# Will this change to a Trainium2 kernel pass its check?

The kernel runs 3 model parts in a row (starcoder3, gmlpb, pe) on the 8 cores of one Trainium2 chip. It is written with Tile and Bass and kept as a source tree under src/, which a build step joins into one file. The check builds it, runs it in the instruction-level simulator with the race detector on, and compares the outputs with a reference. The source before the change passes.

## The change

~~~diff
--- a/src/common/exchange.py
+++ b/src/common/exchange.py
@@ -32,18 +32,20 @@
         return self._send(name, out, in_, after, sizes, repeat=pattern)
     def scatter(self, name, out, in_, pattern, after=(), **sizes):
         return self._send(name, out, in_, after, sizes, rearrange=pattern)
-    def to_root(self, name, out_of, in_, after=()):
-        return self._direct(name, lambda rank: [(0, out_of(rank), in_)], 16, ROOT_TOTAL, after)
+    def to_root(self, name, parts_of, after=()):
+        n = len(parts_of(0))
+        return self._direct(name, lambda rank: [(0, out, in_) for out, in_ in parts_of(rank)], 16 * n, ROOT_TOTAL * n, after, True)
     def to_group(self, name, parts_of, after=()):
         near = lambda rank: [(4 * (rank // 4) + r, out, in_) for out, in_ in parts_of(rank) for r in range(4)]
         n = 16 * len(near(0))
-        return self._direct(name, near, n, n, after)
-    def _direct(self, name, sends_of, most, total, after):
+        return self._direct(name, near, n, n, after, False)
+    def _direct(self, name, sends_of, most, total, after, to_root):
         arrived = Count(self.tc, "x_" + name)
         i, lane = self._lane()
-        self.pool.wait(*after)
         local, arrivals = {}, [0] * 8
         for arm in self.pool.e.switch_core_id():
+            for count, n in after:
+                self.pool.e.wait_ge(count.sem, n)
             rank, base = arm.logical % 8, arm.logical - arm.logical % 8
             engines = 0
             for to, out, in_ in sends_of(rank):
@@ -56,7 +58,7 @@
             local[rank] = engines
             if engines < most:
                 self.pool.e.nop().then_inc(lane.sem, most - engines)
-            if total == ROOT_TOTAL and rank:
+            if to_root and rank:
                 self.pool.e.nop().then_inc(arrived.sem, total)
         assert all(a == total or not a for a in arrivals), arrivals
         self.last[i] = self.read = lane.expect(most)
--- a/src/pe/mlp.py
+++ b/src/pe/mlp.py
@@ -43,12 +43,12 @@
     bias = (s.c["ones"][96:97, :48], s.rows_c[96:97, :], s.m["ebd"])
     b, ps, mark = fold_halves(s, s.egot, range(TILES), 512, [s.m["egot", 0], s.m["egot", 1]], ring, bias)
     dve.wait(mark, s.m["els_m"], s.m["ex2s"], *s.m["down_over"])
-    out = s.all2[:, :].rearrange("(i s p) f -> s i p f", s=8, p=16)
     for j in range(2):
         js = slice(512 * j, 512 * j + 512)
         m = dve.mark(dve.e.tensor_tensor(s.y2[:, js], ps[64 * j : 64 * j + 48, :], s.elm[:, js], ALU.mult))
         dve.wait(m)
         marks.append(dve.mark(dve.e.tensor_tensor(s.y2[:, js], s.y2[:, js], s.ex2s.rearrange("p R f -> p (R f)")[:, js], ALU.add)))
     ring.give(b, m)
-    s.m["all2"] = s.exchange.to_root("y2", lambda rank: out[rank], s.y2, marks)
+    rows = lambda rank: [(s.all2[16 * rank : 16 * rank + 16, i], s.y2[16 * i : 16 * i + 16, :]) for i in range(TILES)]
+    s.m["all2"] = s.exchange.to_root("y2", rows, marks)
 
--- a/src/pe/plan.py
+++ b/src/pe/plan.py
@@ -23,7 +23,7 @@
     s.epart, s.egot, s.y2 = b.take("epart", [128, TILES, D]), b.take("egot", [128, TILES, D]), b.take("y2", [48, D])
     s.elm = region(s, "E", 28672).take("elm", [48, D])
     s.ebo = region(s, "F", 24 * 1024 + 1536).take("ebo", [1, 128])
-    s.all2 = s.nc.dram_tensor("all2", [T, D], s.y2.dtype)
+    s.all2 = region(s, "E").take("all2", [128, TILES, D])
     s.out1 = s.nc.dram_tensor("out1", [512, 512], s.y2.dtype)
     g = region(s, "G", 2304, 4864)
     s.ecos, s.esin = g.take("ecos", [128, T]), g.take("esin", [128, T])
--- a/src/schedule.py
+++ b/src/schedule.py
@@ -50,11 +50,11 @@
 def finish(s, done):
     s.pool.wait(*s.exchange.last)
     s.pool.mark(s.pool.e.nop())
-    shown = {"all2": s.all2, "out1": s.out1, **{("all0", r): t for r, t in enumerate(s.all0)}}
+    shown = {"all2": s.all2, "out1": s.out1[:, :], **{("all0", r): t[:, :] for r, t in enumerate(s.all0)}}
     for key, t in shown.items():
         count, n = s.m[key]
-        done[count.sem, n] = [t[:, :]]
-    rest = [t[:] for t in s.arena.placed]
+        done[count.sem, n] = [t]
+    rest = [t[:] for t in s.arena.placed if t.name.rsplit("/", 1)[-1].rsplit("_", 1)[0] != "all2"]
     for e in (s.pe, s.act, s.dve, s.pool):
         done[e.sem, e.n] = []
     done[s.act.sem, s.act.n] = rest + [b[:] for b in s.arena.banks]
@@ -63,5 +63,5 @@
         nc.sync.dma_start(out=outs[0][:, f * 512 : (f + n) * 512], in_=s.all0[r][:, :])
         if r == 0:
             nc.sync.dma_start(out=outs[1], in_=s.out1[:, :])
-    nc.sync.dma_start(out=outs[2], in_=s.all2[:, :])
+    nc.sync.dma_start(out=outs[2].rearrange("(i p) f -> p i f", p=128), in_=s.all2)
 
--- a/src/star/down.py
+++ b/src/star/down.py
@@ -65,6 +65,6 @@
 def send_rows(s, r):
     f, w = ROWS[r]
     out = s.all0[r][:, :].rearrange("(i s p) f -> s i p f", s=8, p=16)
-    ready = [s.m["y0", j] for j in range(f, f + w)]
-    s.m["all0", r] = s.exchange.to_root(f"y0_{r}", lambda rank: out[rank], s.y0[:, f * 512 : (f + w) * 512], ready)
+    ready = [m for j in range(f, f + w) for m in s.m["y0", j]]
+    s.m["all0", r] = s.exchange.to_root(f"y0_{r}", lambda rank: [(out[rank], s.y0[:, f * 512 : (f + w) * 512])], ready)
 
--- a/src/star/order.py
+++ b/src/star/order.py
@@ -54,7 +54,7 @@
         if k == 16:
             s.m["tables"] = rope.tables(s, s.raw_tables, s.m["tables_raw"], 5, 64, True, s.wide, s.turn_ring, (s.cos, s.sin))
     out.load(s, s.pid["sp"])
-    up.load(s, 0, 12, [])
+    up.load(s)
     s.m["rows_gone"] = [(s.dve, s.dve.n), (s.pe, s.pe.n)]
     first.gain(s, 1, s.dve)
     qkv.send_kv(s, 0, *accs[3], B(3))
@@ -66,7 +66,6 @@
     qkv.send_kv(s, 1, *next(qkv.block(s, 1, None, accs)), accs)
     for part in qkv.block(s, 1, 0, accs):
         pass
-    up.load(s, 12, 24, [s.m["kv_all", 0], s.m["kv_all", 1]])
     qkv.evacuate(s, 1, 0, *part, accs)
     qkv.rotate(s, 1, 0, s.flip_ring)
     qkv.receive_kv(s, 0)
--- a/src/star/up.py
+++ b/src/star/up.py
@@ -6,8 +6,8 @@
     s.wu = region(s, "A").take("wu", [128, 24, 768])
     q = region(s, "G", s.q_byte)
     s.hid = q.take("hid", [128, 6, T])
-def load(s, first, last, after):
-    s.m["wu"] = [*s.m.get("wu", []), *s.stream.slices(s.wu[:, first:last], rows(s.ins[N + "w_up"])[:, first:last], 4, after)]
+def load(s):
+    s.m["wu"] = s.stream.slices(s.wu, rows(s.ins[N + "w_up"]), 4)
 def block(s, c, m, ring):
     f, n = CHUNKS[c]
     t0, w = f * 128, n * 128
~~~

## Review

The change touches exchange.py, mlp.py, plan.py, schedule.py, down.py, order.py and up.py. How do _send, _direct, lane and after lists in src/common/exchange.py work before the change?

~~~text
$ cat -n src/common/exchange.py | sed -n '1,80p'
1	from concourse.replica_groups import CoreAddress, get_dma_mask_from_physical, logical_to_physical_core_id
2	from src.common.clock import Count
3	ALL = [list(range(8))]
4	LANES = 6
5	ROOT_TOTAL = 96
6	class Exchange:
7	    def __init__(self, tc, pool):
8	        self.tc, self.pool, self.n = tc, pool, 0
9	        self.lanes = [Count(tc, f"sent{i}") for i in range(LANES)]
10	        self.last = [None] * LANES
11	    def _lane(self):
12	        i = self.n % LANES
13	        self.n += 1
14	        self.pool.wait(self.last[i])
15	        return i, self.lanes[i]
16	    def _send(self, name, out, in_, after, sizes, **form):
17	        arrived = Count(self.tc, "x_" + name)
18	        barrier = {} if self.n else dict(bir_kernel_barrier=ALL)
19	        i, lane = self._lane()
20	        self.pool.wait(*after)
21	        self.pool.e.remote_dma_broadcast_einops(out, in_, arrived.sem, lane.sem, sizes=sizes or None, **form, **barrier)
22	        self.last[i] = self.read = lane.expect(self.pool.e.remote_dma_broadcast_local_sem_inc)
23	        return arrived.expect(16)
24	    def signal(self, name, after=()):
25	        arrived = Count(self.tc, "x_" + name)
26	        i, lane = self._lane()
27	        self.pool.wait(*after)
28	        ins = self.pool.e.remote_sem_update_broadcast(arrived.sem, lane.sem).ins
29	        self.last[i] = lane.expect(ins.local_sem_inc())
30	        return arrived.expect(ins.remote_sem_inc())
31	    def gather(self, name, out, in_, pattern, after=(), **sizes):
32	        return self._send(name, out, in_, after, sizes, repeat=pattern)
33	    def scatter(self, name, out, in_, pattern, after=(), **sizes):
34	        return self._send(name, out, in_, after, sizes, rearrange=pattern)
35	    def to_root(self, name, out_of, in_, after=()):
36	        return self._direct(name, lambda rank: [(0, out_of(rank), in_)], 16, ROOT_TOTAL, after)
37	    def to_group(self, name, parts_of, after=()):
38	        near = lambda rank: [(4 * (rank // 4) + r, out, in_) for out, in_ in parts_of(rank) for r in range(4)]
39	        n = 16 * len(near(0))
40	        return self._direct(name, near, n, n, after)
41	    def _direct(self, name, sends_of, most, total, after):
42	        arrived = Count(self.tc, "x_" + name)
43	        i, lane = self._lane()
44	        self.pool.wait(*after)
45	        local, arrivals = {}, [0] * 8
46	        for arm in self.pool.e.switch_core_id():
47	            rank, base = arm.logical % 8, arm.logical - arm.logical % 8
48	            engines = 0
49	            for to, out, in_ in sends_of(rank):
50	                phys = logical_to_physical_core_id(base + to, arm.node_id_4)
51	                peer, mask = CoreAddress.from_physical(phys), get_dma_mask_from_physical(arm.pa.phys, phys)
52	                self.pool.e.remote_dma(out, in_, arrived.sem, lane.sem, peer.pnc, peer.rid, mask)
53	                engines += mask.bit_count()
54	                if rank not in local:
55	                    arrivals[to] += mask.bit_count()
56	            local[rank] = engines
57	            if engines < most:
58	                self.pool.e.nop().then_inc(lane.sem, most - engines)
59	            if total == ROOT_TOTAL and rank:
60	                self.pool.e.nop().then_inc(arrived.sem, total)
61	        assert all(a == total or not a for a in arrivals), arrivals
62	        self.last[i] = self.read = lane.expect(most)
63	        return arrived.expect(total)
~~~

Lines 44 and 20 show that after goes through pool.wait before the remote write; for line 44 the change issues raw wait_ge inside each arm of switch_core_id instead. Open hazards so far: lost or unflattened waits, and counts of 96 times n. How does src/common/clock.py implement Count.expect, wait and mark, and which entries does wait skip or flatten?

~~~text
$ cat -n src/common/clock.py | sed -n '1,80p'
1	class Count:
2	    def __init__(self, tc, name):
3	        self.name, self.sem, self.n = name, tc.alloc_semaphore(name), 0
4	    def add(self, ins, by=1):
5	        ins.then_inc(self.sem, by)
6	        return self.expect(by)
7	    def expect(self, by):
8	        self.n += by
9	        return (self, self.n)
10	class Clock(Count):
11	    def __init__(self, tc, engine, name):
12	        super().__init__(tc, name)
13	        self.e, self.seen = engine, {}
14	    def wait(self, *marks):
15	        for mark in marks:
16	            if mark is None:
17	                continue
18	            if isinstance(mark, list):
19	                self.wait(*mark)
20	                continue
21	            count, n = mark
22	            if self.seen.get(count.name, 0) < n:
23	                self.e.wait_ge(count.sem, n)
24	                self.seen[count.name] = n
25	    def mark(self, ins):
26	        return self.add(ins)
27	class Ring:
28	    def __init__(self, slots):
29	        self.slots, self.credit, self.n = slots, [[] for _ in slots], 0
30	    def take(self, clock):
31	        i, slot, marks = self.open()
32	        clock.wait(*marks)
33	        return i, slot
34	    def open(self):
35	        i = self.n % len(self.slots)
36	        self.n += 1
37	        marks, self.credit[i] = self.credit[i], None
38	        assert marks is not None, "the slot's last readers come later in the program"
39	        return i, self.slots[i], marks
40	    def give(self, i, *marks):
41	        self.credit[i] = [*(self.credit[i] or []), *marks]
~~~

clock.py lines 14 to 24 show Clock.wait skips None, flattens lists and drops marks already seen; the new loop unpacks pairs alone, so nested lists in after would break the build. The diff shows all2 in DRAM before the change; with it, all2 takes the start of region E. Hazard: a peer writing all2 on the root while the root still uses other tiles there. What do the tiles and readers in src/star/down.py show?

~~~text
$ cat -n src/star/down.py | sed -n '1,75p'
1	from src.common.fold import fold
2	from src.common.kit import ALU, rows
3	from src.common.plan import region
4	from src.star.config import N, CHUNKS, TILES, D
5	GROUPS = ((0, 1), (1, 2), (3, 3))
6	ROWS = ((0, 1), (1, 2), (3, 2), (5, 1))
7	def place(s):
8	    s.wd = region(s, "B").take("wd", [128, 6, D])
9	    e = region(s, "E")
10	    one = e.take("part1", [128, TILES, 1024])
11	    s.bd80 = region(s, "E").take("bd80", [80, D])
12	    s.part = [region(s, "E", 10240).take("part0", [128, TILES, 512]), one, e.take("part2", [128, TILES, 1536])]
13	    s.got = [region(s, "G", s.xown_byte).take("got0", [128, TILES, 512])]
14	    d = region(s, "D")
15	    s.got += [d.take(f"got{j}", [128, TILES, 512]) for j in range(1, 6)]
16	    s.y0 = region(s, "C").take("y0", [80, D])
17	    s.all0 = [s.nc.dram_tensor(f"all0_{r}", [640, 512 * n], s.y0.dtype) for r, (_, n) in enumerate(ROWS)]
18	def load(s, after):
19	    s.m["bd80"] = s.stream.load(s.bd80, s.ins[N + "b_down"].partition_broadcast(80), after)
20	    s.m["wd"] = s.stream.slices(s.wd, rows(s.ins[N + "w_down"]), 1)
21	def send_residual(s):
22	    s.m["x2s"] = s.exchange.scatter("x2", s.x2s, s.x2, "R (S p) i f -> S (i p) R f", [s.m["x2", t] for t in range(TILES)])
23	    s.m["residual_sent"] = s.exchange.read
24	def add_bias(s):
25	    x = s.x2s.rearrange("p R f -> p (R f)")
26	    s.dve.wait(s.m["x2s"], s.m["bd80"])
27	    s.m["x2b"] = s.dve.mark(s.dve.e.tensor_tensor(x, x, s.bd80, ALU.add))
28	def partial(s, j, t, ring, clock):
29	    pe = s.pe
30	    g = next(i for i, (f, n) in enumerate(GROUPS) if f <= j < f + n)
31	    at = 512 * (j - GROUPS[g][0])
32	    c = next(i for i, (f, n) in enumerate(CHUNKS) if f <= t < f + n)
33	    b, ps = ring.take(pe)
34	    pe.wait(s.m["hid", c])
35	    for k in range(6):
36	        pe.wait(s.m["wd"][k])
37	        last = pe.e.matmul(ps, lhsT=s.hid[:, k, t * 128 : (t + 1) * 128], rhs=s.wd[:, k, j * 512 : (j + 1) * 512], start=k == 0, stop=k == 5)
38	    done = pe.mark(last)
39	    over = (s.m["mixall_read"], s.m.get("x2b"), s.m["part_sent", 0] if g == 2 else None)
40	    clock.wait(done, *over)
41	    out = s.part[g][:, t, at : at + 512]
42	    mark = clock.mark(clock.e.copy(out, ps) if clock is s.act else clock.e.tensor_copy(out, ps))
43	    ring.give(b, mark)
44	    s.m.setdefault(("partial", g), {})[j, t] = mark
45	def send(s, j, t0=0, n=TILES, after=None):
46	    g, first = next((i, f) for i, (f, w) in enumerate(GROUPS) if f <= j < f + w)
47	    at = slice(512 * (j - first), 512 * (j - first) + 512)
48	    marks = [m for (jj, t), m in s.m["partial", g].items() if jj == j and t0 <= t < t0 + n]
49	    if (j, t0) == (0, 0):
50	        marks.append(s.exchange.signal("free", [s.m["residual_sent"], *s.m["h_read"]]))
51	    tiles = slice(t0, t0 + n)
52	    mark = s.exchange.scatter(f"dn{j}_{t0}", s.got[j][:, tiles], s.part[g][:, tiles, at], "R (S p) i f -> S (R p) i f", [*marks, after])
53	    s.m.setdefault(("got", j), []).append(mark)
54	    s.m.setdefault(("part_sent", g), []).append(s.exchange.read)
55	def own(s, j, tiles, ring, clock):
56	    js, first, rows = slice(j * 512, (j + 1) * 512), 16 * tiles[0], 16 * (tiles[-1] + 1)
57	    res = s.x2s.rearrange("p R f -> p (R f)")[:rows, js]
58	    b, ps, mark = fold(s, s.got[j], tiles, rows, s.m["got", j], ring, res, s.m["x2b"])
59	    clock.wait(mark)
60	    out, src = s.y0[first:rows, js], ps[first:]
61	    done = clock.mark(clock.e.copy(out, src) if clock is s.act else clock.e.tensor_copy(out, src))
62	    ring.give(b, done)
63	    s.m["folded", j] = mark
64	    s.m["y0", j] = [*s.m.get(("y0", j), []), done]
65	def send_rows(s, r):
66	    f, w = ROWS[r]
67	    out = s.all0[r][:, :].rearrange("(i s p) f -> s i p f", s=8, p=16)
68	    ready = [s.m["y0", j] for j in range(f, f + w)]
69	    s.m["all0", r] = s.exchange.to_root(f"y0_{r}", lambda rank: out[rank], s.y0[:, f * 512 : (f + w) * 512], ready)
~~~

down.py lines 10 to 12 show part1 and bd80 start region E too, and line 52 sends part1 to peers, so all2 on the root needs those sends done first. Line 64 shows y0 marks are lists, which the change flattens. What do the lines of src/pe/mlp.py order before the y2 send?

~~~text
$ cat -n src/pe/mlp.py | sed -n '1,60p'
1	from src.common.fold import fold_halves
2	from src.common.kit import ALU, ACT
3	from src.pe.config import N, T, D, TILES
4	def up(s, ring):
5	    pe, act, dve, blocks = s.pe, s.act, s.dve, []
6	    for m in range(4):
7	        b, ps = ring.take(pe)
8	        pe.wait(s.m["e", "w_up"], s.m["eh2"])
9	        for k in range(8):
10	            last = pe.e.matmul(ps[:, :T], lhsT=s.ew["w_up"][:, k, m * 128 : (m + 1) * 128], rhs=s.eh2[:, k], start=k == 0, stop=k == 7)
11	        blocks.append((b, ps[:, :T], pe.mark(last)))
12	    rstd, shift = s.espread[:, 0], s.espread[:, 1]
13	    dve.wait(*s.m["spread"], s.m["egw"])
14	    for m, (b, ps, done) in enumerate(blocks):
15	        i, tmp = s.etmp.take(dve)
16	        dve.wait(done)
17	        x = dve.mark(dve.e.tensor_tensor(tmp[:, 0], ps, rstd, ALU.mult))
18	        ring.give(b, x)
19	        dve.wait(x)
20	        x = dve.mark(dve.e.scalar_tensor_tensor(tmp[:, 1], shift, s.egw[:, m, 0:1], tmp[:, 0], ALU.mult, ALU.add))
21	        act.wait(x)
22	        mark = act.mark(act.e.activation(s.ehid[:, m], tmp[:, 1], ACT.Gelu_apprx_tanh, bias=s.egw[:, m, 1:2], scale=1.0))
23	        s.etmp.give(i, mark)
24	    s.m["ehid"] = mark
25	def down(s, ring):
26	    pe, marks = s.pe, []
27	    for j in range(2):
28	        for t in range(TILES):
29	            b, ps = ring.take(pe)
30	            pe.wait(s.m["e", "w_down"], s.m["ehid"])
31	            for k in range(4):
32	                last = pe.e.matmul(ps, lhsT=s.ehid[:, k, t * 128 : (t + 1) * 128], rhs=s.ew["w_down"][:, k, j * 512 : (j + 1) * 512], start=k == 0, stop=k == 3)
33	            done = pe.mark(last)
34	            clock = s.dve if t % 2 else s.act
35	            clock.wait(done, *s.m["down_over"])
36	            out = s.epart[:, t, j * 512 : (j + 1) * 512]
37	            mark = clock.mark(clock.e.copy(out, ps) if clock is s.act else clock.e.tensor_copy(out, ps))
38	            ring.give(b, mark)
39	            marks.append(mark)
40	        s.m["egot", j] = s.exchange.scatter(f"edn{j}", s.egot[:, :, j * 512 : (j + 1) * 512], s.epart[:, :, j * 512 : (j + 1) * 512], "R (S p) i f -> S (R p) i f", marks)
41	def own(s, ring):
42	    dve, marks = s.dve, []
43	    bias = (s.c["ones"][96:97, :48], s.rows_c[96:97, :], s.m["ebd"])
44	    b, ps, mark = fold_halves(s, s.egot, range(TILES), 512, [s.m["egot", 0], s.m["egot", 1]], ring, bias)
45	    dve.wait(mark, s.m["els_m"], s.m["ex2s"], *s.m["down_over"])
46	    out = s.all2[:, :].rearrange("(i s p) f -> s i p f", s=8, p=16)
47	    for j in range(2):
48	        js = slice(512 * j, 512 * j + 512)
49	        m = dve.mark(dve.e.tensor_tensor(s.y2[:, js], ps[64 * j : 64 * j + 48, :], s.elm[:, js], ALU.mult))
50	        dve.wait(m)
51	        marks.append(dve.mark(dve.e.tensor_tensor(s.y2[:, js], s.y2[:, js], s.ex2s.rearrange("p R f -> p (R f)")[:, js], ALU.add)))
52	    ring.give(b, m)
53	    s.m["all2"] = s.exchange.to_root("y2", lambda rank: out[rank], s.y2, marks)
~~~

mlp.py line 45 waits for the fold's mark, els_m, ex2s and the local down_over. Row order of all2 agrees between line 46 and the change. How does src/schedule.py place tiles, order the stages and run finish, where the change drops all2 from rest?

~~~text
$ cat -n src/schedule.py | sed -n '1,70p'
1	from contextlib import ExitStack
2	from src.common import consts, vectors
3	from src.common.banks import Banks
4	from src.common.kit import F32
5	from src.common.plan import region
6	from src.common.state import State
7	from src.gmlp import order as gmlp
8	from src.gmlp import plan as gplan
9	from src.pe import order as pe
10	from src.pe import plan as eplan
11	from src.star import attend, down, first, norm2, out, qkv, up
12	from src.star import order as star
13	def run(tc, ins, outs):
14	    with ExitStack() as stack:
15	        s = State(tc, ins, stack)
16	        s.banks = Banks(s.arena)
17	        nc = tc.nc
18	        s.pid = {n: e.partition_id() for n, e in (("sp", nc.sync), ("pool", nc.gpsimd), ("dve", nc.vector), ("act", nc.scalar))}
19	        place(s)
20	        done = {}
21	        with tc.tile_critical(name="all", done=done):
22	            star.front(s)
23	            star.back(s)
24	            gmlp.run(s)
25	            pe.run(s)
26	            finish(s, done)
27	        with tc.If(s.pid["sp"] == 0):
28	            store(tc.nc, s, outs)
29	def place(s):
30	    g = s.g = region(s, "G")
31	    consts.place(s, g)
32	    vectors.place(s, g)
33	    s.cos, s.sin = g.take("cos", [128, 640]), g.take("sin", [128, 640])
34	    s.comb = g.take("comb", [128, 144])
35	    s.eps, s.bq_scaled = g.take("eps", [128, 1], F32), g.take("bq_scaled", [128, 3], F32)
36	    s.ga, s.ba = g.take("ga", [128, 24]), g.take("ba", [128, 24])
37	    early = s.early = region(s, "B", 28 * 1024)
38	    s.wide = [early.take(f"wide{i}", [128, 5, 128]) for i in range(2)]
39	    s.raw_tables = [early.take(n + "_raw", [128, 5, 64]) for n in ("cos", "sin")]
40	    first.place(s)
41	    out.place(s)
42	    norm2.place(s)
43	    s.q_byte = g.at_ - g.first
44	    qkv.place(s)
45	    up.place(s)
46	    attend.place(s)
47	    down.place(s)
48	    gplan.place(s)
49	    eplan.place(s)
50	def finish(s, done):
51	    s.pool.wait(*s.exchange.last)
52	    s.pool.mark(s.pool.e.nop())
53	    shown = {"all2": s.all2, "out1": s.out1, **{("all0", r): t for r, t in enumerate(s.all0)}}
54	    for key, t in shown.items():
55	        count, n = s.m[key]
56	        done[count.sem, n] = [t[:, :]]
57	    rest = [t[:] for t in s.arena.placed]
58	    for e in (s.pe, s.act, s.dve, s.pool):
59	        done[e.sem, e.n] = []
60	    done[s.act.sem, s.act.n] = rest + [b[:] for b in s.arena.banks]
61	def store(nc, s, outs):
62	    for r, (f, n) in enumerate(down.ROWS):
63	        nc.sync.dma_start(out=outs[0][:, f * 512 : (f + n) * 512], in_=s.all0[r][:, :])
64	        if r == 0:
65	            nc.sync.dma_start(out=outs[1], in_=s.out1[:, :])
66	    nc.sync.dma_start(out=outs[2], in_=s.all2[:, :])
~~~

mlp.py lines 40 to 53 leave open which sends the root has completed before a peer writes all2. In what order does src/star/order.py, from line 80 on, issue the dn scatters?

~~~text
$ cat -n src/star/order.py | sed -n '80,159p'
80	        qkv.rotate(s, 1, j, s.flip_ring)
81	    qkv.receive_kv(s, 1)
82	    qkv.rotate(s, 1, None, s.flip_ring)
83	    qkv.turn_v(s, (3, 4), s.flip_ring)
84	    s.attention = units
85	def _small_loads(s):
86	    raw = Count(s.tc, "tables_raw")
87	    for t, n in ((s.ga, "g_a"), (s.ba, "b_a")):
88	        raw.add(s.act.e.dma_start(out=t, in_=s.ins[N + n].rearrange("(p k) -> p k", p=128)), 16)
89	    for t, n in zip(s.raw_tables, ("cos", "sin")):
90	        s.m["tables_raw"] = raw.add(s.act.e.dma_start(out=t, in_=s.ins[N + n].rearrange("(p t) w -> p t w", p=128)), 16)
91	def _units(s):
92	    for u in range(18):
93	        if u < 15:
94	            attend.scores(s, u, s.score_ring)
95	            attend.start(s, u, s.score_ring)
96	        if u >= 3 and u % 3 == 2:
97	            attend.product(s, (u - 5) // 3, s.mix_ring)
98	            attend.send(s, (u - 5) // 3)
99	        if 1 <= u < 16:
100	            attend.finish(s, u - 1)
101	        if 2 <= u < 17:
102	            attend.turn(s, u - 2, s.flip_ring)
103	        yield
104	def back(s):
105	    B = s.banks.ring
106	    wo = B(0, 1)
107	    for _ in range(5):
108	        next(s.attention)
109	    for t in range(5):
110	        for third, _ in enumerate(out.tile(s, t, wo)):
111	            next(s.attention, None)
112	            if t in (2, 3) and third == 0:
113	                norm2.turn(s, t - 2, s.flip_ring)
114	        norm2.send_stats(s, t)
115	        if t:
116	            norm2.normalise(s, t - 1)
117	    s.m["mixall_read"] = [(s.pe, s.pe.n)]
118	    attention_over = [(s.pe, s.pe.n), (s.dve, s.dve.n), (s.act, s.act.n), (s.pool, s.pool.n), *s.m["mix_read"]]
119	    ring = B(2, 3, 4)
120	    norm2.turn(s, 2, s.flip_ring)
121	    up.block(s, 0, 0, ring)
122	    norm2.turn(s, 3, s.flip_ring)
123	    norm2.normalise(s, 4)
124	    up.block(s, 0, 1, ring)
125	    up.block(s, 0, 2, ring)
126	    norm2.turn(s, 4, s.flip_ring)
127	    down.send_residual(s)
128	    for m in range(3, 6):
129	        up.block(s, 0, m, ring)
130	    down.load(s, [s.m["h2", 4], *s.m["mixall_read"], *(s.m["acc", 1, j] for j in range(3)), s.m["vT", 1], s.m["kv_read", 1]])
131	    gplan.load_first(s, attention_over)
132	    down.add_bias(s)
133	    s.down_ring = B(5, 6, 7, 0)
134	    for m in range(6):
135	        up.block(s, 1, m, ring)
136	        if m == 4:
137	            for t in range(2):
138	                down.partial(s, 0, t, s.down_ring, (s.dve, s.act)[t % 2])
139	            down.send(s, 0, 0, 2)
140	    up_over = [(s.pe, s.pe.n), (s.act, s.act.n)]
141	    for t in (2, 3):
142	        down.partial(s, 0, t, s.down_ring, (s.dve, s.act)[t % 2])
143	    down.send(s, 0, 2, 2)
144	    gplan.load_second(s, up_over, s.m["got", 0])
145	    eplan.load_early(s, up_over)
146	    s.bulk = iter([(0, 4)] + [(j, t) for j in range(1, 6) for t in range(5)])
147	    fill(s, 1)
148	    down.send(s, 0, 4, 1)
149	    fill(s, 2)
150	    down.own(s, 0, range(4), s.down_ring, s.act)
151	def fill(s, n):
152	    for _ in range(n):
153	        j, t = next(s.bulk, (None, None))
154	        if j is None:
155	            return
156	        down.partial(s, j, t, s.down_ring, s.act)
~~~

schedule.py line 51 has pool wait for the last send of each lane; lines 53 to 60 show done for all2. The remaining order lies in gmlp and pe. Which callers of to_group, to_root, down_over, send_rows and exchange forms exist, and in what shape is after given there?

~~~text
$ grep -rnE 'to_group|to_root|down_over|send_rows|exchange\.(scatter|gather|signal)|down\.send|exchange\.last' src
src/pe/mlp.py:35:            clock.wait(done, *s.m["down_over"])
src/pe/mlp.py:40:        s.m["egot", j] = s.exchange.scatter(f"edn{j}", s.egot[:, :, j * 512 : (j + 1) * 512], s.epart[:, :, j * 512 : (j + 1) * 512], "R (S p) i f -> S (R p) i f", marks)
src/pe/mlp.py:45:    dve.wait(mark, s.m["els_m"], s.m["ex2s"], *s.m["down_over"])
src/pe/mlp.py:53:    s.m["all2"] = s.exchange.to_root("y2", lambda rank: out[rank], s.y2, marks)
src/pe/order.py:14:        down.send(s, j, after=s.m["all1", 0])
src/pe/order.py:37:    s.m["down_over"] = [(s.pe, s.pe.n)]
src/pe/order.py:45:    down.send(s, 5)
src/pe/order.py:47:    down.send_rows(s, 1)
src/pe/order.py:53:    down.send_rows(s, 2)
src/pe/order.py:56:    down.send_rows(s, 3)
src/pe/attend.py:36:    s.m["emixall"] = s.exchange.gather("emix", s.emixall, s.emix, "R p t -> S p R t", [s.m["emix", h] for h in (0, 1)])
src/pe/out.py:25:    s.m["est"] = s.exchange.gather("est", s.egot_st, s.est, "R p i t -> S p R i t", [s.m["ex2", t] for t in range(TILES)])
src/pe/out.py:27:    s.m["ex2s"] = s.exchange.scatter("ex2", s.ex2s, s.ex2, "R (S p) i f -> S (i p) R f", [s.m["ex2", t] for t in range(TILES)])
src/pe/out.py:39:    s.m["eh2"] = s.exchange.gather("eh", s.eh2, s.ehown, "R p t -> S p R t", [mark])
src/schedule.py:51:    s.pool.wait(*s.exchange.last)
src/common/exchange.py:35:    def to_root(self, name, out_of, in_, after=()):
src/common/exchange.py:37:    def to_group(self, name, parts_of, after=()):
src/gmlp/order.py:32:            down.send_rows(s, 0)
src/gmlp/gate.py:30:    s.m["gate"] = s.exchange.scatter(f"gate{b}", s.gate, s.mixed, "R (S p) i f -> S (i p) R f", marks)
src/gmlp/gate.py:64:        s.m["all1", first] = s.exchange.gather(f"y1_{first}", out, in_, "R (i p) f -> S (R p) i f", [ready], p=16)
src/gmlp/enter.py:58:    s.m["sv"] = s.exchange.scatter(f"sv{b}", s.sv, v, "R (i p) (S f) -> S (R p) i f", [done], p=16)
src/star/down.py:22:    s.m["x2s"] = s.exchange.scatter("x2", s.x2s, s.x2, "R (S p) i f -> S (i p) R f", [s.m["x2", t] for t in range(TILES)])
src/star/down.py:50:        marks.append(s.exchange.signal("free", [s.m["residual_sent"], *s.m["h_read"]]))
src/star/down.py:52:    mark = s.exchange.scatter(f"dn{j}_{t0}", s.got[j][:, tiles], s.part[g][:, tiles, at], "R (S p) i f -> S (R p) i f", [*marks, after])
src/star/down.py:65:def send_rows(s, r):
src/star/down.py:69:    s.m["all0", r] = s.exchange.to_root(f"y0_{r}", lambda rank: out[rank], s.y0[:, f * 512 : (f + w) * 512], ready)
src/star/norm2.py:17:    s.m["stats", t] = s.exchange.gather(f"st{t}", s.norm_got[t], s.norm_st[:, t], "R p t -> S p R t", [s.m["x2", t]])
src/star/norm2.py:37:    s.m["h2", t] = s.exchange.gather(f"h{t}", s.h2[:, t], s.hown[t], "R p h t -> S p R h t", [mark])
src/star/order.py:127:    down.send_residual(s)
src/star/order.py:139:            down.send(s, 0, 0, 2)
src/star/order.py:143:    down.send(s, 0, 2, 2)
src/star/order.py:148:    down.send(s, 0, 4, 1)
src/star/attend.py:61:    s.m["mixall", t] = s.exchange.gather(f"mix{t}", s.mixall[t], s.mix[t], "R p h t -> S p R h t", [s.m["mix", t]])
src/star/qkv.py:62:    s.m["kv_all", p] = s.exchange.to_group(f"kv{p}", parts_of, [mark])
~~~

qkv.py line 62 gives to_group a list of one mark, and to_root has two callers, mlp.py line 53 and down.py line 69. The lines read so far leave open the order of the pool's sends from dn1 to y2. down_over is set at line 37 of src/pe/order.py. What stands between the dn scatters, edn scatters and the y2 send there?

~~~text
$ cat -n src/pe/order.py | sed -n '1,70p'
1	from src.common import consts
2	from src.pe import attend, enter, mlp, out, plan, qkv
3	from src.star import down
4	from src.star.order import fill
5	def run(s):
6	    B = s.banks.ring
7	    consts.build_late(s)
8	    qkv.tables(s, B(1, 2))
9	    fill(s, 3)
10	    enter.own_columns(s, s.pid["pool"])
11	    plan.store_y1(s)
12	    enter.normalise(s, [B(i) for i in (1, 2, 3, 4)])
13	    for j in (1, 2, 3, 4):
14	        down.send(s, j, after=s.m["all1", 0])
15	    big, small = B(1, 2), B(3, 4)
16	    sr, tr, mr = B(6, 7), B(3, 4), B(5)
17	    k, q = qkv.block(s, "w_k", big), qkv.block(s, "w_q", big)
18	    qkv.evacuate(s, "w_k", k, big, small)
19	    v = qkv.block(s, "w_v", big)
20	    qkv.evacuate(s, "w_q", q, big, small)
21	    qkv.evacuate(s, "w_v", v, big, small)
22	    for u in range(9):
23	        if u < 6:
24	            attend.scores(s, u, sr)
25	            attend.start(s, u, sr)
26	        if 1 <= u < 7:
27	            attend.finish(s, u - 1)
28	        if u == 1:
29	            qkv.turn_v(s, small)
30	            fill(s, 1)
31	        if u in (5, 8):
32	            attend.product(s, (u - 5) // 3, mr)
33	        if 2 <= u < 8:
34	            attend.turn(s, u - 2, tr)
35	    attend.send(s)
36	    fill(s, 99)
37	    s.m["down_over"] = [(s.pe, s.pe.n)]
38	    own = lambda j: down.own(s, j, range(5), B(0), s.act)
39	    own(1)
40	    out.weight_sums(s, B(4))
41	    for t in range(3):
42	        out.tile(s, t, B(1, 2))
43	    out.send_stats(s)
44	    out.send_x2(s, B(3))
45	    down.send(s, 5)
46	    own(2)
47	    down.send_rows(s, 1)
48	    own(3)
49	    out.statistics(s, [B(6), B(7)])
50	    mlp.up(s, B(1, 2, 3, 4))
51	    out.send_residual(s)
52	    own(4)
53	    down.send_rows(s, 2)
54	    mlp.down(s, B(4, 5, 6, 7))
55	    own(5)
56	    down.send_rows(s, 3)
57	    mlp.own(s, B(1, 2))
~~~

pe/order.py shows dn1 to dn4 (lines 13 and 14) issued before the edn scatters of line 54. Before the change, star/order.py line 69 loads rows 12 to 24 of wu after both kv_all marks, so a lost wait is a hazard. Which lines of src/star place tiles, and which of them lie in regions A and E?

~~~text
$ grep -rnE 'region\(|\.take\("|\.take\(f"|\.take\(n' src/star
src/star/down.py:8:    s.wd = region(s, "B").take("wd", [128, 6, D])
src/star/down.py:9:    e = region(s, "E")
src/star/down.py:10:    one = e.take("part1", [128, TILES, 1024])
src/star/down.py:11:    s.bd80 = region(s, "E").take("bd80", [80, D])
src/star/down.py:12:    s.part = [region(s, "E", 10240).take("part0", [128, TILES, 512]), one, e.take("part2", [128, TILES, 1536])]
src/star/down.py:13:    s.got = [region(s, "G", s.xown_byte).take("got0", [128, TILES, 512])]
src/star/down.py:14:    d = region(s, "D")
src/star/down.py:15:    s.got += [d.take(f"got{j}", [128, TILES, 512]) for j in range(1, 6)]
src/star/down.py:16:    s.y0 = region(s, "C").take("y0", [80, D])
src/star/first.py:7:    f, b, d = region(s, "F"), region(s, "B"), region(s, "D")
src/star/first.py:8:    s.x = Ring([f.take(f"xin{i}", [128, D]) for i in range(4)])
src/star/first.py:9:    s.wq = b.take("wq", [128, 24, 384])
src/star/first.py:10:    s.wk, s.wv = s.early.take("wk", [128, 24, 32]), s.early.take("wv", [128, 24, 32])
src/star/first.py:11:    s.hT = (d.take("hTa", [128, 24, 384]), d.take("hTb", [128, 24, 256]))
src/star/first.py:12:    s.ln_junk = region(s, "D", 18432).take("ln_junk", [128, D])
src/star/first.py:13:    s.gab = s.early.take("gab", [128, 2, 24], F32)
src/star/first.py:14:    s.ln_small = s.early.take("ln_small", [128, TILES, 44], F32)
src/star/norm2.py:9:    t = region(s, "G", 2304, 2304 + 2560)
src/star/norm2.py:10:    s.norm_st = t.take("norm_st", [128, TILES, 2], F32)
src/star/norm2.py:11:    s.norm_got = [t.take(f"norm_got{i}", [128, 8, 2], F32) for i in range(TILES)]
src/star/norm2.py:12:    s.norm_c = [t.take(f"norm_c{i}", [128, 7], F32) for i in range(TILES)]
src/star/norm2.py:13:    s.hn = Ring([t.take(f"hn{i}", [128, 384]) for i in range(2)])
src/star/norm2.py:14:    s.hown = [s.g.take(f"hown{i}", [128, 3, 128]) for i in range(TILES)]
src/star/norm2.py:15:    s.h2 = region(s, "D").take("h2", [128, TILES, 8, 3, 128])
src/star/up.py:6:    s.wu = region(s, "A").take("wu", [128, 24, 768])
src/star/up.py:7:    q = region(s, "G", s.q_byte)
src/star/up.py:8:    s.hid = q.take("hid", [128, 6, T])
src/star/attend.py:7:    f = region(s, "F")
src/star/attend.py:9:    s.pT = Ring([f.take(f"pT{i}", [128, 4, 3, 128]) for i in range(2)])
src/star/attend.py:10:    s.mix = [f.take(f"mix{t}", [128, 3, 128]) for t in range(TILES)]
src/star/attend.py:11:    e = region(s, "E")
src/star/attend.py:12:    s.mixall = [e.take(f"mixall{t}", [128, 8, 3, 128]) for t in range(TILES)]
src/star/qkv.py:10:    s.q, s.k, s.vT, s.v = (g.take(n, sh) for n, sh in (("q", [128, 3, T]), ("k", [128, T]), ("vT", [128, T]), ("v", [128, 5, 128])))
src/star/qkv.py:12:    s.rope_s = Ring([g.take(f"rope_s{i}", [128, 384]) for i in range(4)])
src/star/qkv.py:13:    s.rope_a, s.rope_b = (Ring([g.take(f"rope_{n}{i}", [128, 384]) for i in range(2)]) for n in "ab")
src/star/qkv.py:14:    s.x2s = region(s, "G", at).take("x2s", [80, 8, 384])
src/star/qkv.py:15:    c = region(s, "B", 18432)
src/star/qkv.py:16:    s.wkv_own = c.take("wkv_own", [128, 24, 64])
src/star/qkv.py:17:    s.kv_own = [c.take(f"kv_own{p}", [128, n // 2]) for p, (_, n) in enumerate(PASSES)]
src/star/qkv.py:18:    s.kv_all = [c.take(f"kv_all{p}", [128, 2, 2, n // 2]) for p, (_, n) in enumerate(PASSES)]
(47 lines in all)
~~~

Which lines of src/ hold the literal "E" or "A"?

~~~text
$ grep -rnE '"[AE]"|Region\(|arena\.(take|at|place)' src
src/pe/plan.py:7:    f, a, c, b = region(s, "F"), region(s, "A"), region(s, "C", 6144), region(s, "B")
src/pe/plan.py:24:    s.elm = region(s, "E", 28672).take("elm", [48, D])
src/pe/plan.py:33:    s.ewide = [r.take("ewide0", [128, TILES, 128]), region(s, "A", 30592).take("ewide1", [128, TILES, 128])]
src/pe/plan.py:36:    s.etmp = Ring([region(s, "A", 3072 * i).take(f"etmp{i}", [128, 2, T], F32) for i in range(2)])
src/pe/plan.py:37:    s.espread = region(s, "A", 17408).take("espread", [128, 2, T], F32)
src/pe/plan.py:39:    s.ehilo, s.erows = q.take("ehilo", [128, TILES, 2, 2]), region(s, "A", 14336).take("erows", [2, 2, T])
src/schedule.py:57:    rest = [t[:] for t in s.arena.placed]
src/common/arena.py:28:        t = self.arena.at(name, self.at_, shape, dtype)
src/common/plan.py:5:    "A": (30, 66),
src/common/plan.py:9:    "E": (150, 180),
src/common/plan.py:14:    return Region(s.arena, a * KB + first, a * KB + last if last else b * KB)
src/gmlp/plan.py:5:    f, c, a = region(s, "F"), region(s, "C", 6144), region(s, "A")
src/star/down.py:9:    e = region(s, "E")
src/star/down.py:11:    s.bd80 = region(s, "E").take("bd80", [80, D])
src/star/down.py:12:    s.part = [region(s, "E", 10240).take("part0", [128, TILES, 512]), one, e.take("part2", [128, TILES, 1536])]
src/star/up.py:6:    s.wu = region(s, "A").take("wu", [128, 24, 768])
src/star/attend.py:11:    e = region(s, "E")
~~~

The literal "A" stands in common/plan.py, pe/plan.py, gmlp/plan.py and up.py, so wu rows 12 to 24 meet later tiles alone. The grep also pointed to src/common/arena.py line 28. How are tiles aliased and named there, and how is placed filled, which the name filter in finish and the overlaps depend on?

~~~text
$ cat -n src/common/arena.py | sed -n '1,60p'
1	from src.common.kit import BF, F32, KB
2	SBUF_BYTES = 206 * KB
3	WIDTH = {BF: 2, F32: 4}
4	class Arena:
5	    def __init__(self, nc, stack):
6	        self.nc, self.placed, self.names = nc, [], set()
7	        self.start = (nc.sbuf_base + 31) // 32 * 32
8	        self.slab = stack.enter_context(nc.sbuf_tensor("slab", [128, SBUF_BYTES // 2], BF))
9	        assert nc.sbuf_base >= self.start + SBUF_BYTES
10	        self.banks = [stack.enter_context(nc.psum_tensor(f"bank{i}", [128, 512], F32)) for i in range(8)]
11	    def at(self, name, byte, shape, dtype=BF):
12	        n = WIDTH[dtype]
13	        for s in shape[1:]:
14	            n *= s
15	        assert byte % 32 == 0 and byte + n <= SBUF_BYTES, (name, byte, n)
16	        assert name not in self.names, name
17	        self.names.add(name)
18	        t = self.nc.alloc_sbuf_tensor_at(name, list(shape), dtype, offset=self.start + byte)
19	        self.placed.append(t)
20	        return t[tuple(slice(None) for _ in shape)]
21	class Region:
22	    def __init__(self, arena, first, last):
23	        self.arena, self.first, self.last, self.at_ = arena, first, last, first
24	    def take(self, name, shape, dtype=BF):
25	        n = WIDTH[dtype]
26	        for s in shape[1:]:
27	            n *= s
28	        t = self.arena.at(name, self.at_, shape, dtype)
29	        self.at_ += (n + 31) // 32 * 32
30	        assert self.at_ <= self.last, (name, self.at_, self.last)
31	        return t
32	    def reset(self):
33	        self.at_ = self.first
~~~

arena.py lines 18 and 19 show overlaid tiles at fixed offsets. Among what was not opened are src/common/stream.py, src/common/fold.py, the body of src/star/qkv.py and the exact place of the ex2 and eh sends.

## Verdict

1. all2 moves from DRAM to the start of region E: 3*1024*2 = 6144 bytes, over mixall, bd80 and part1. part0 and part2 start at 10240 and elm at 28672, clear of it.
2. A peer's y2 needs egot, hence the root's edn scatters (mlp.py 40 to 45). Ahead of those, pe/order.py issues dn3, dn4, emix, est, dn5, y0_1 and y0_2, among other sends, after dn2. With six lanes (exchange.py 11 to 15), the root's pool has waited for dn1 and dn2, so part1 was read. part1's writer waits for x2b and mixall_read (down.py 39), which closes bd80 and mixall.
3. y2 sends three rows of parts: arrivals 3*96 = 288, local 48. The nop adds 288 on the other ranks, and the flag replaces the test on 96.
4. Waits move into the arms. The marks are flat pairs, since down.py now flattens y0.
5. wu rows 12 to 24 lose the kv_all wait. wu fills region A, whose other tiles are in gmlp and pe, so no earlier tile is overwritten. down.load keeps its own waits.
6. finish lists all2 under its arrival count; other aliases stay in rest. Row mapping agrees.
7. The heaviest risk, part1 against all2, is ordered by the lanes; the kernel likely passes.

Forecast: passes.

## The check

~~~text
tile_stack_starcoder3_gmlpb_pe.py: 39 modules, 1748 lines
Relative error of output 0 in the simulator: 5.228e-03
Relative error of output 1 in the simulator: 7.730e-03
Relative error of output 2 in the simulator: 8.410e-03
1 passed
~~~

## What the pass rests on

The check answered that the changed kernel passes, with relative errors of 5.228e-03, 7.730e-03 and 8.410e-03. The change moved the waits for the source data from the pool's common code into each arm. Which lines of the changed src/common/exchange.py now hold these waits, and does anything else in _direct wait for the source's writer?

~~~text
$ cat -n src/common/exchange.py | sed -n '35,66p'
35	    def to_root(self, name, parts_of, after=()):
36	        n = len(parts_of(0))
37	        return self._direct(name, lambda rank: [(0, out, in_) for out, in_ in parts_of(rank)], 16 * n, ROOT_TOTAL * n, after, True)
38	    def to_group(self, name, parts_of, after=()):
39	        near = lambda rank: [(4 * (rank // 4) + r, out, in_) for out, in_ in parts_of(rank) for r in range(4)]
40	        n = 16 * len(near(0))
41	        return self._direct(name, near, n, n, after, False)
42	    def _direct(self, name, sends_of, most, total, after, to_root):
43	        arrived = Count(self.tc, "x_" + name)
44	        i, lane = self._lane()
45	        local, arrivals = {}, [0] * 8
46	        for arm in self.pool.e.switch_core_id():
47	            for count, n in after:
48	                self.pool.e.wait_ge(count.sem, n)
49	            rank, base = arm.logical % 8, arm.logical - arm.logical % 8
50	            engines = 0
51	            for to, out, in_ in sends_of(rank):
52	                phys = logical_to_physical_core_id(base + to, arm.node_id_4)
53	                peer, mask = CoreAddress.from_physical(phys), get_dma_mask_from_physical(arm.pa.phys, phys)
54	                self.pool.e.remote_dma(out, in_, arrived.sem, lane.sem, peer.pnc, peer.rid, mask)
55	                engines += mask.bit_count()
56	                if rank not in local:
57	                    arrivals[to] += mask.bit_count()
58	            local[rank] = engines
59	            if engines < most:
60	                self.pool.e.nop().then_inc(lane.sem, most - engines)
61	            if to_root and rank:
62	                self.pool.e.nop().then_inc(arrived.sem, total)
63	        assert all(a == total or not a for a in arrivals), arrivals
64	        self.last[i] = self.read = lane.expect(most)
65	        return arrived.expect(total)
~~~

Lines 47 and 48 of exchange.py hold the waits of every arm on the source's writer; in _direct the other wait that was read is the lane's, at line 44, for an earlier send. Both lines are taken away. Does the check then report an unwritten or unordered source, and for which tensor?

Lines 47 and 48 of exchange.py make the pool wait, inside the arm a core runs, for the marks of the source's writer before remote_dma reads it: kv_own for to_group, y0 and y2 for to_root. The lane wait of line 44 covers an earlier send alone. Without the two lines the pool may send kv_own0 before the source's writer has written it. The bytes of kv_own in region B are likely unwritten then, so the check should fail at the first such read.

~~~diff
--- a/src/common/exchange.py
+++ b/src/common/exchange.py
@@ -44,8 +44,6 @@
         i, lane = self._lane()
         local, arrivals = {}, [0] * 8
         for arm in self.pool.e.switch_core_id():
-            for count, n in after:
-                self.pool.e.wait_ge(count.sem, n)
             rank, base = arm.logical % 8, arm.logical - arm.logical % 8
             engines = 0
             for to, out, in_ in sends_of(rank):
~~~

The build should succeed and the run should fail at the first K and V send: the read of kv_own0 is likely reported as uninitialized, or as a RaceCondition against the source's writer.

~~~text
tile_stack_starcoder3_gmlpb_pe.py: 39 modules, 1746 lines
E   concourse.bass_interp.WorkerFailure: Worker process crashed during simulation: 1 (exit code 1), 2 (exit code 1), 3 (exit code 1), 4 (exit code 1), 5 (exit code 1), 6 (exit code 1), 7 (exit code 1), 8 (exit code 1)
E   Worker 1 raised RuntimeError: Attempt to read data for sbuf tensor timed_kernel/kv_own0_171 (id: 76) accessed memory that's uninitialized [len(self.mem_ids) = 209]
E   caused by RuntimeError: in instruction I-993: OpDebugInfo(OpDebugInfoData { op_name: None, tensorizer_id: None, filename: Some("tile_stack_starcoder3_gmlpb_pe.py"), lineno: Some(176), bass_funcname: Some("common_exchange__Exchange._direct"), kernel_name: Some("test_tile_stack_starcoder3_gmlpb_pe:timed_kernel"), 
E   (The other workers' errors are in this exception's `raised`, and on stderr.)
1 failed
~~~

## Why

In the changed src/common/exchange.py, `_direct` has the pool wait inside each arm, at lines 47 and 48, for the marks in `after` before it issues `remote_dma`; src/star/qkv.py line 62 gives the K and V sends one such mark. The changed kernel passed. With those two lines removed, worker 1 reported an uninitialized read of `kv_own0` in `_direct`, and all eight workers crashed. The runs do not isolate why `all2` may share bytes with `part1`, why the early `wu` load is safe, or that one nop may add 288. By the lines, the lane waits before the `edn` scatters cover `dn1` and `dn2`. In these runs, the direct sends held with the pool's wait for `after` ahead of `remote_dma`, before the switch or inside the arm, and a K and V send failed with neither.

Read before the verdict: src/common/exchange.py:1-80, src/common/clock.py:1-80, src/star/down.py:1-75, src/pe/mlp.py:1-60, src/schedule.py:1-70, src/star/order.py:80-159, src/pe/order.py:1-70, src/common/arena.py:1-60.
